# Will this change to a Trainium2 kernel pass its check?

The kernel runs 3 model parts in a row (qformer, siglip, santa) on the 8 cores of one Trainium2 chip. It is written with Tile and Bass and kept as a source tree under src/, which a build step joins into one file. The check builds it, runs it in the instruction-level simulator with the race detector on, and compares the outputs with a reference. The source before the change passes.

## The change

~~~diff
--- a/src/common/norm.py
+++ b/src/common/norm.py
@@ -46,12 +46,12 @@
         fill.pop(0)(s)
     pe.wait(a)
     a = pe.did(chain(nc, var, [(ones[:], sq[:, j, :]) for j in [*range(own), *range(twice)]]))
-    if fill:
-        fill.pop(0)(s)
     act.wait(a)
     a = act.did(nc.scalar.activation(rstd, var, ACT.Ln, scale=1.0 / (128 * n), bias=k.consts.eps(eps)))
     act.wait(a)
     a = act.did(nc.scalar.activation(rstd, rstd, ACT.Exp, scale=-0.5))
+    if fill:
+        fill.pop(0)(s)
     dve.wait(a, g)
     return out, dve.did(nc.vector.tensor_tensor(out, out, over(rstd, n), ALU.mult))
 
--- a/src/common/setup.py
+++ b/src/common/setup.py
@@ -17,6 +17,7 @@
         nc.vector.wait_ge(k.eye_sem, 16)
         s.dve.did(nc.vector.tensor_copy(c.ident[:], c.id32[:]))
         c.fill(k, s)
+        k.warm.fill(k, s)
         heads.zeros(k, s, p)
         s.pool.settle()
         s.pool.did(nc.gpsimd.memset(k.stack3.raw[:], 0.0))
--- /dev/null
+++ b/src/common/warm.py
@@ -0,0 +1,11 @@
+BANK = 7
+class Warm:
+    def __init__(self, put, dtype):
+        self.source = put("warm", [128, 512], dtype)
+    def fill(self, k, s):
+        s.pool.settle()
+        return s.pool.did(k.nc.gpsimd.memset(self.source[:], 1.0))
+def warm(k, n):
+    for _ in range(n):
+        k.nc.tensor.matmul(k.arena.bank(BANK), lhsT=k.consts.ones[:], rhs=k.warm.source[:], start=True, stop=True)
+
--- a/src/qformer/layer.py
+++ b/src/qformer/layer.py
@@ -3,32 +3,38 @@
 from src.common.lines import Section
 from src.common.matmul import blocks_of, fold
 from src.common.out_proj import project
+from src.common.warm import warm
 from src.qformer import cross_attention, heads, inputs, memory, residual, self_attention
 from src.qformer.plan import CROSS, MEMORY, SELF
 ALU = mybir.AluOpType
 BLOCKS = (128, 128, 128)
 def self_half(k, p):
     with Section(k, "q_self") as s:
+        warm(k, 8)
         marks = inputs.turn_x(k, s, p)
-        a = k.stack.turn(k, s, 7)
+        a = k.stack.turn(k, s, 6)
         for line in (s.act, s.dve, s.pool):
             line.wait(a)
         b = heads.mask_bias(k, s, p, "q_b_q", 0)
         s.act.wait(b)
         marks = self_attention.project(k, s, p, marks)
-        own = lambda s: inputs.turn_own(k, s, p, 7, a)
-        fill = [lambda s: memory.turn(k, s, p, own(s))]
+        fill = [lambda s: memory.turn(k, s, p, inputs.turn_own(k, s, p, 6, a))]
         self_attention.run(k, s, p, marks, fill)
     k.x.scatter("mix0", p.mix_got[0][:], p.mix_give[:])
-def out_half(k, p, n, w, names, before=None, fill=()):
-    with Section(k, f"q_out{n}") as s:
-        if before:
-            before(s)
-        ps, a = project(k, s, w, lambda c: p.mix_got[n][:, c, :], 8, 6, 0)
-        residual.close(k, s, p, ps, a, names, fill)
-    k.x.gather(f"x{n}", p.x_all[n][:], p.x_give[:].rearrange("p j t -> p (j t)"))
+def first_out(k, p):
+    with Section(k, "q_out0") as s:
+        keys = lambda b, *tiles: memory.keys(k, s, p, b, tiles)
+        keys(0, 0, 1)
+        ps, a = project(k, s, p.w_o, lambda c: p.mix_got[0][:, c, :], 8, 6, 0)
+        marks = []
+        def rest(s):
+            memory.keys_out(k, s, p, 0, marks[-1])
+            memory.keys_out(k, s, p, 1, keys(1, 0, 1, 2, 3))
+        fill = [lambda s: keys(0, 2), lambda s: marks.append(keys(0, 3)), rest]
+        residual.close(k, s, p, ps, a, ("q_g_a", "q_b_a", None), fill)
+    k.x.gather("x0", p.x_all[0][:], p.x_give[:].rearrange("p j t -> p (j t)"))
+    k.x.scatter("k", p.kT[:], p.k_give[:])
 def values(k, p):
-    k.x.scatter("k", p.kT[:], p.k_give[:])
     with Section(k, "q_values") as s:
         a = k.stack2.turn(k, s, 5)
         s.dve.wait(a)
@@ -48,15 +54,17 @@
         marks = down(k, s, p.w_down, p.hid, marks, 6, BLOCKS, p.y_give, (3, 4, 5))
         s.hand(p.y_give, *marks)
         k.stack3.turn(k, s, 6)
+        warm(k, 12)
     k.x.scatter("y", p.y_got[:], p.y_give[:])
-def first_out(k, p):
-    fill = [lambda s: memory.keys(k, s, p, 1, (0, 1)), lambda s: memory.keys(k, s, p, 1, (2, 3))]
-    out_half(k, p, 0, p.w_o, ("q_g_a", "q_b_a", None), lambda s: memory.keys(k, s, p, 0, range(4)), fill)
-    values(k, p)
 def second_out(k, p):
-    out_half(k, p, 1, p.w_co, ("q_g_c", "q_b_c", "q_b_down"))
+    with Section(k, "q_out1") as s:
+        warm(k, 8)
+        ps, a = project(k, s, p.w_co, lambda c: p.mix_got[1][:, c, :], 8, 6, 0)
+        fill = [lambda s: warm(k, 2), lambda s: warm(k, 3), lambda s: warm(k, 14)]
+        residual.close(k, s, p, ps, a, ("q_g_c", "q_b_c", "q_b_down"), fill)
+    k.x.gather("x1", p.x_all[1][:], p.x_give[:].rearrange("p j t -> p (j t)"))
 def close(k, s, p):
     ps = k.arena.bank(0)[:, 0:192]
     a = s.pe.did(fold(k.nc, k.consts.ident, ps, p.y_got))
-    return residual.close(k, s, p, ps.rearrange("p (j t) -> p j t", t=32), a, ("q_g_m", "q_b_m", None), end=True)
+    return residual.close(k, s, p, ps.rearrange("p (j t) -> p j t", t=32), a, ("q_g_m", "q_b_m", None), [lambda s: warm(k, 2), lambda s: warm(k, 3), lambda s: warm(k, 4)], end=True)
 
--- a/src/qformer/memory.py
+++ b/src/qformer/memory.py
@@ -4,24 +4,24 @@
 def starts(c):
     return c // 2 * 192 + c % 2 * 64
 def turn(k, s, p, free):
-    for bank, (lo, hi) in zip(MEMORY, ((0, 8), (8, 11))):
-        if lo:
-            s.pe.wait(free)
-        ps, ins = turn_blocks(k, [p.mem_nat[:, 128 * j : 128 * j + 128] for j in range(lo, hi)], bank, 128)
+    for lo, hi in ((0, 8), (8, 11)):
+        s.pe.wait(free)
+        ps, ins = turn_blocks(k, [p.mem_nat[:, 128 * j : 128 * j + 128] for j in range(lo, hi)], MEMORY[0], 128)
         a = s.pe.did(ins)
         s.act.wait(a)
-        s.act.did(k.nc.scalar.copy(p.memT[:, lo:hi, :], ps))
+        free = s.act.did(k.nc.scalar.copy(p.memT[:, lo:hi, :], ps))
 def keys(k, s, p, b, tiles):
     nc, ps = k.nc, k.arena.bank(MEMORY[b])
     for t in tiles:
         at, here = starts(4 * b + t), ps[:, 128 * t : 128 * t + 128]
         chain(nc, here, [(p.w_ck[:, j, at : at + 128], p.memT[:, j, :]) for j in range(11)], stop=False)
         ins = nc.tensor.matmul(here, lhsT=p.rows[:, at : 128 + at], rhs=k.consts.ones[0:1, :], start=False, stop=True)
-    if 3 in tiles:
-        a = s.pe.did(ins)
-        s.act.wait(a)
-        a = s.act.did(nc.scalar.copy(p.k_give[:, 4 * b : 4 * b + 4, :], ps.rearrange("p (s r) -> p s r", r=128)))
-        s.hand(MEMORY[b], a)
+    return s.pe.did(ins)
+def keys_out(k, s, p, b, ready):
+    s.act.wait(ready)
+    ps = k.arena.bank(MEMORY[b])
+    a = s.act.did(k.nc.scalar.copy(p.k_give[:, 4 * b : 4 * b + 4, :], ps.rearrange("p (s r) -> p s r", r=128)))
+    s.hand(MEMORY[b], a)
 def values(k, s, p):
     nc = k.nc
     for b, bank in enumerate(MEMORY):
--- a/src/qformer/plan.py
+++ b/src/qformer/plan.py
@@ -1,8 +1,8 @@
 from src.common.arena import BF, F32
 from src.common.attend import Rings
 SELF = Rings(rows=(0, 1), shifted=(2, 3), sums=(5,), outputs=(4,))
-CROSS = Rings(rows=(0, 1), shifted=(2, 3), sums=(5, 7), outputs=(4, 6))
-MEMORY = (6, 7)
+CROSS = Rings(rows=(0, 1), shifted=(2, 3), sums=(5,), outputs=(4, 6))
+MEMORY = (6, 5)
 class Plan:
     def __init__(self, m):
         p = m.early.put
--- a/src/santa/layer.py
+++ b/src/santa/layer.py
@@ -3,7 +3,7 @@
 def turn_keys(k, p):
     with Section(k, "t_keys") as s:
         s.pool.did(k.nc.gpsimd.memset(p.q_got[:, 8:16, :], 0.0))
-        keys.turn(k, s, p, (4, 5, 6, 7))
+        keys.turn(k, s, p, (3, 4, 5, 6))
 def attention_half(k, p):
     dma = k.v_row_sem
     with Section(k, "t_new") as s:
@@ -18,7 +18,7 @@
 def out_half(k, p):
     nc, ones, ident = k.nc, k.consts.ones, k.consts.ident
     with Section(k, "t_out") as s:
-        ps = k.arena.bank(7)[0:96, 0:256]
+        ps = k.arena.bank(0)[0:96, 0:256]
         nc.tensor.matmul(ps, lhsT=ones[0:1, 0:96], rhs=p.rows[:, 128:384], start=True, stop=False)
         res = p.res_got[:].rearrange("p c (b i) -> p (c b) i", i=2)
         for i in range(2):
--- a/src/schedule.py
+++ b/src/schedule.py
@@ -7,6 +7,7 @@
 from src.common.rows_out import natural, store
 from src.common.setup import more_vectors, setup
 from src.common.stream import Stream
+from src.common.warm import Warm
 from src.common.vectors import Columns, Stack
 from src.qformer import layer as qformer
 from src.qformer import load as qformer_load
@@ -43,7 +44,7 @@
         self.stack, self.stack2, self.stack3 = Stack(put, "stack", 21), Stack(put, "stack2", 40), Stack(put, "stack3", 100)
         columns = Columns(self.stack, self.stack2, self.stack3)
         self.col, self.wide = columns.col, columns.wide
-        self.stream = Stream(self)
+        self.stream, self.warm = Stream(self), Warm(put, BF)
         self.y0_all = self.nc.dram_tensor("y0_all", [256, 768], BF)
         self.y1_all = self.nc.dram_tensor("y1_all", [256, 1152], BF)
 def between(k, p, s):
--- a/src/siglip/attention.py
+++ b/src/siglip/attention.py
@@ -9,7 +9,7 @@
 def project(k, s, p):
     nc, pe = k.nc, s.pe
     marks = []
-    for i, bank in enumerate((4, 5, 6, 7)):
+    for i, bank in enumerate((4, 5, 6, 3)):
         ps = k.arena.bank(bank)[0:108, 0:256]
         a = pe.did(chain(nc, ps, [(p.w_qkv[:, j, i, :], blocks_of(p.x_all[0], 32, j)) for j in range(9)]))
         bias = k.col(f"s_pack{i}", parts=108)
--- a/src/siglip/layer.py
+++ b/src/siglip/layer.py
@@ -3,6 +3,7 @@
 from src.common.lines import Section
 from src.common.matmul import blocks_of, fold
 from src.common.out_proj import project
+from src.common.warm import warm
 from src.siglip import attention as heads
 from src.siglip import residual
 from src.siglip.config import FF_BLOCKS
@@ -13,6 +14,7 @@
 def attention(k, p):
     with Section(k, "s_attention") as s:
         heads.run(k, s, p)
+        warm(k, 10)
     k.x.scatter("s_mix", p.mix_got[:], p.mix_give[:])
 def out(k, p):
     with Section(k, "s_out") as s:
@@ -27,6 +29,7 @@
         marks = up(k, s, p.w_up, lambda j: blocks_of(p.x_all[1], 32, j), 9, FF_BLOCKS, lambda m: bias(k, m), p.hid, (0, 1, 2))
         marks = down(k, s, p.w_down, p.hid, marks, 9, FF_BLOCKS, p.y_give, (3, 4, 5, 6))
         s.hand(p.y_give, *marks)
+        warm(k, 12)
     k.x.scatter("s_y", p.y_got[:], p.y_give[:])
 def close(k, s, p):
     ps = k.arena.bank(0)[:, 0:288]
--- a/src/siglip/plan.py
+++ b/src/siglip/plan.py
@@ -1,6 +1,6 @@
 from src.common.arena import BF, F32
 from src.common.attend import Rings
-ATTEND = Rings(rows=(0, 1), shifted=(2, 3), sums=(5,), outputs=(6, 7))
+ATTEND = Rings(rows=(0, 1), shifted=(2, 3), sums=(5,), outputs=(6, 4))
 class Plan:
     def __init__(self, m):
         p = m.siglip.put
--- a/src/siglip/residual.py
+++ b/src/siglip/residual.py
@@ -1,5 +1,6 @@
 from concourse import mybir
 from src.common.norm import layer_norm, total
+from src.common.warm import warm
 ALU = mybir.AluOpType
 def enter(k, s, p, y0T, ready):
     nc, wide = k.nc, k.wide
@@ -11,7 +12,7 @@
         s.dve.did(nc.vector.tensor_tensor(p.xb[:, lo:hi, :], y0T[:, 0 : hi - lo, :], wide("s_b_o", 32, lo, hi), ALU.add))
 def middle(k, s, p, ps, ready):
     nc, wide = k.nc, k.wide
-    out, a = layer_norm(k, s, total(k, ps, p.xb, p.r), [ready], 9, 0, 32, 1e-6, lambda lo, hi: wide("s_g_m", 32, lo, hi), 1)
+    out, a = layer_norm(k, s, total(k, ps, p.xb, p.r), [ready], 9, 0, 32, 1e-6, lambda lo, hi: wide("s_g_m", 32, lo, hi), 1, [lambda s: warm(k, 2), lambda s: warm(k, 3), lambda s: warm(k, 14)])
     s.dve.wait(a)
     a = s.dve.did(nc.vector.tensor_tensor(p.x_give[:], out, wide("s_b_m", 32), ALU.add))
     s.hand(p.x_give, a)
~~~

## Review

The change moves PSUM banks, adds warm matmuls on bank 7 and reorders the memory keys. In what order does src/schedule.py run the sections, and where is the warm tile to be placed by put?

~~~text
$ cat -n src/schedule.py | sed -n '1,80p'
1	from src.common.arena import BF, F32, Arena
2	from src.common.attend import Scratch
3	from src.common.consts import Consts
4	from src.common.exchange import Exchanges
5	from src.common.lines import Section
6	from src.common.norm import Norm
7	from src.common.rows_out import natural, store
8	from src.common.setup import more_vectors, setup
9	from src.common.stream import Stream
10	from src.common.vectors import Columns, Stack
11	from src.qformer import layer as qformer
12	from src.qformer import load as qformer_load
13	from src.qformer.plan import Plan as QformerPlan
14	from src.santa import layer as santa
15	from src.santa import load as santa_load
16	from src.santa import residual as santa_residual
17	from src.santa.plan import Plan as SantaPlan
18	from src.siglip import layer as siglip
19	from src.siglip import load as siglip_load
20	from src.siglip import residual as siglip_residual
21	from src.siglip.pack import pack
22	from src.siglip.plan import Plan as SiglipPlan
23	NAMES = ("k", "v", "mix0", "x0", "mix1", "x1", "y", "y0", "s_x0", "s_mix", "s_x1", "s_y", "y1", "t_res", "t_h", "t_q", "t_mix", "t_y")
24	class Memory:
25	    def __init__(self, a):
26	        self.kept = a.region("kept", 25 * 1024)
27	        self.early = a.region("early", 42752)
28	        self.outs = a.region("outs", 24576)
29	        self.siglip = a.region("siglip", 29120)
30	        self.santa = a.region("santa", 24576)
31	        self.work = a.region("work", 62 * 1024)
32	        self.last = self.work.again(36 * 1024)
33	class State:
34	    def __init__(self, tc, ins, outs):
35	        self.tc, self.nc, self.ins, self.outs = tc, tc.nc, ins, outs
36	        self.arena = Arena(self.nc)
37	        self.memory = m = Memory(self.arena)
38	        put = m.kept.put
39	        self.sems = {n: tc.alloc_semaphore("line_" + n) for n in ("pe", "act", "dve", "pool")}
40	        self.eye_sem, self.setup_sem, self.v_row_sem = (tc.alloc_semaphore(n) for n in ("eye", "setup", "v_row"))
41	        self.vector_sems = [tc.alloc_semaphore(f"vectors{i}") for i in range(2)]
42	        self.consts, self.norm, self.attn = Consts(self, put), Norm(put), Scratch(put)
43	        self.stack, self.stack2, self.stack3 = Stack(put, "stack", 21), Stack(put, "stack2", 40), Stack(put, "stack3", 100)
44	        columns = Columns(self.stack, self.stack2, self.stack3)
45	        self.col, self.wide = columns.col, columns.wide
46	        self.stream = Stream(self)
47	        self.y0_all = self.nc.dram_tensor("y0_all", [256, 768], BF)
48	        self.y1_all = self.nc.dram_tensor("y1_all", [256, 1152], BF)
49	def between(k, p, s):
50	    with Section(k, "q_end") as sec:
51	        a = qformer.close(k, sec, p)
52	        siglip_residual.enter(k, sec, s, p.y0T, a)
53	    k.x.gather("s_x0", s.x_all[0][:], siglip.flat(s.x_give))
54	    natural(k, "y0_rows", p.y0T, p.y0, 6, (3,))
55	    k.x.gather_rows("y0", k.y0_all[:, :], p.y0[:])
56	def last(k, s, t):
57	    with Section(k, "s_end") as sec:
58	        santa_residual.enter(k, sec, t, s.y1T, siglip.close(k, sec, s))
59	    k.x.gather("t_h", t.h_all[:], siglip.flat(t.h_give))
60	    k.x.scatter("t_res", t.res_got[:], t.res_give[:].rearrange("p (s f) -> p s f", s=8))
61	    natural(k, "y1_rows", s.y1T, s.y1, 9, (4, 5))
62	    k.x.gather_rows("y1", k.y1_all[:, :], s.y1[:])
63	def run(tc, ins, outs):
64	    k = State(tc, ins, outs)
65	    m, st = k.memory, k.stream
66	    p, s, t = QformerPlan(m), SiglipPlan(m), SantaPlan(m)
67	    with tc.manual_schedule():
68	        k.x = Exchanges(k, NAMES, [*p.shared(), *s.shared(), *t.shared(), k.y0_all, k.y1_all])
69	        qformer_load.tokens(k, p, st)
70	        setup(k, p)
71	        pid = k.nc.sync.partition_id()
72	        qformer_load.first(k, p, st, pid)
73	        qformer.self_half(k, p)
74	        more_vectors(k, "vectors2", k.nc.scalar, k.vector_sems[0], k.stack2, qformer_load.later_vectors(k, p, k.stack2))
75	        st.after(p.mix_got[0])
76	        qformer_load.cross(k, p, st, pid)
77	        qformer.first_out(k, p)
78	        st.after(p.x_all[0])
79	        qformer_load.late(k, p, st)
80	        siglip_load.vectors(k, k.stack3)
~~~

Schedule.py line 38 sets put to the kept region. Lines 67 to 80 showed the order through first_out and the loading calls. What follows line 80, and which sections run last?

~~~text
$ cat -n src/schedule.py | sed -n '80,125p'
80	        siglip_load.vectors(k, k.stack3)
81	        more_vectors(k, "vectors3", k.nc.sync, k.vector_sems[1], k.stack3, santa_load.vectors(k, t, k.stack3))
82	        qformer.cross_half(k, p)
83	        st.after(p.mix_got[1])
84	        siglip_load.loads(k, s, st)
85	        qformer.second_out(k, p)
86	        st.after(p.x_all[1])
87	        siglip_load.ffn_weights(k, s, st, ("w_up",))
88	        qformer.ffn(k, p, lambda sec: pack(k, sec, s))
89	        st.after(p.y_got)
90	        siglip_load.out_weights(k, s, st)
91	        between(k, p, s)
92	        st.after(s.x_all[0])
93	        siglip_load.ffn_weights(k, s, st, ("w_down",))
94	        santa_load.cache(k, "k_past", t.k_nat, st)
95	        siglip.attention(k, s)
96	        st.after(s.mix_got)
97	        santa_load.cache(k, "v_past", t.v_nat, st)
98	        santa_load.loads(k, t, st, ("w_k",))
99	        siglip.out(k, s)
100	        santa.turn_keys(k, t)
101	        st.after(s.x_all[1])
102	        santa_load.loads(k, t, st, ("w_v", "w_q", "w_o"))
103	        siglip.ffn(k, s)
104	        last(k, s, t)
105	        store(k, k.outs[0], k.y0_all)
106	        santa.attention_half(k, t)
107	        store(k, k.outs[1], k.y1_all)
108	        santa.out_half(k, t)
109	        k.nc.sync.dma_start(out=outs[2].rearrange("b (s c) -> b s c", s=8), in_=t.y_all[:])
110	        k.x.close()
~~~

The change rewrites most of the section bodies in src/qformer/layer.py. What did the unchanged lines of that file do with banks, stacks and hands before the change?

~~~text
$ cat -n src/qformer/layer.py | sed -n '1,70p'
1	from concourse import mybir
2	from src.common.ffn import down, up
3	from src.common.lines import Section
4	from src.common.matmul import blocks_of, fold
5	from src.common.out_proj import project
6	from src.qformer import cross_attention, heads, inputs, memory, residual, self_attention
7	from src.qformer.plan import CROSS, MEMORY, SELF
8	ALU = mybir.AluOpType
9	BLOCKS = (128, 128, 128)
10	def self_half(k, p):
11	    with Section(k, "q_self") as s:
12	        marks = inputs.turn_x(k, s, p)
13	        a = k.stack.turn(k, s, 7)
14	        for line in (s.act, s.dve, s.pool):
15	            line.wait(a)
16	        b = heads.mask_bias(k, s, p, "q_b_q", 0)
17	        s.act.wait(b)
18	        marks = self_attention.project(k, s, p, marks)
19	        own = lambda s: inputs.turn_own(k, s, p, 7, a)
20	        fill = [lambda s: memory.turn(k, s, p, own(s))]
21	        self_attention.run(k, s, p, marks, fill)
22	    k.x.scatter("mix0", p.mix_got[0][:], p.mix_give[:])
23	def out_half(k, p, n, w, names, before=None, fill=()):
24	    with Section(k, f"q_out{n}") as s:
25	        if before:
26	            before(s)
27	        ps, a = project(k, s, w, lambda c: p.mix_got[n][:, c, :], 8, 6, 0)
28	        residual.close(k, s, p, ps, a, names, fill)
29	    k.x.gather(f"x{n}", p.x_all[n][:], p.x_give[:].rearrange("p j t -> p (j t)"))
30	def values(k, p):
31	    k.x.scatter("k", p.kT[:], p.k_give[:])
32	    with Section(k, "q_values") as s:
33	        a = k.stack2.turn(k, s, 5)
34	        s.dve.wait(a)
35	        s.dve.did(k.nc.vector.tensor_tensor(p.xb[:], p.xb[:], k.wide("q_b_co", 32), ALU.add))
36	        s.pool.wait(a)
37	        heads.mask_bias(k, s, p, "q_b_cq", 1)
38	        memory.values(k, s, p)
39	    k.x.scatter("v", p.v[:], p.v_give[:])
40	def cross_half(k, p):
41	    with Section(k, "q_cross") as s:
42	        cross_attention.run(k, s, p)
43	    k.x.scatter("mix1", p.mix_got[1][:], p.mix_give[:])
44	def ffn(k, p, beside):
45	    with Section(k, "q_ffn") as s:
46	        beside(s)
47	        marks = up(k, s, p.w_up, lambda j: blocks_of(p.x_all[1], 32, j), 6, BLOCKS, lambda m: k.col("q_b_up", m), p.hid, (0, 1, 2))
48	        marks = down(k, s, p.w_down, p.hid, marks, 6, BLOCKS, p.y_give, (3, 4, 5))
49	        s.hand(p.y_give, *marks)
50	        k.stack3.turn(k, s, 6)
51	    k.x.scatter("y", p.y_got[:], p.y_give[:])
52	def first_out(k, p):
53	    fill = [lambda s: memory.keys(k, s, p, 1, (0, 1)), lambda s: memory.keys(k, s, p, 1, (2, 3))]
54	    out_half(k, p, 0, p.w_o, ("q_g_a", "q_b_a", None), lambda s: memory.keys(k, s, p, 0, range(4)), fill)
55	    values(k, p)
56	def second_out(k, p):
57	    out_half(k, p, 1, p.w_co, ("q_g_c", "q_b_c", "q_b_down"))
58	def close(k, s, p):
59	    ps = k.arena.bank(0)[:, 0:192]
60	    a = s.pe.did(fold(k.nc, k.consts.ident, ps, p.y_got))
61	    return residual.close(k, s, p, ps.rearrange("p (j t) -> p j t", t=32), a, ("q_g_m", "q_b_m", None), end=True)
~~~

The change sends the memory turn twice through the first MEMORY bank and splits keys into keys and keys_out. What do the lines of src/qformer/memory.py show, values included?

~~~text
$ cat -n src/qformer/memory.py | sed -n '1,60p'
1	from src.common.matmul import chain
2	from src.common.turn import turn_blocks
3	from src.qformer.plan import MEMORY
4	def starts(c):
5	    return c // 2 * 192 + c % 2 * 64
6	def turn(k, s, p, free):
7	    for bank, (lo, hi) in zip(MEMORY, ((0, 8), (8, 11))):
8	        if lo:
9	            s.pe.wait(free)
10	        ps, ins = turn_blocks(k, [p.mem_nat[:, 128 * j : 128 * j + 128] for j in range(lo, hi)], bank, 128)
11	        a = s.pe.did(ins)
12	        s.act.wait(a)
13	        s.act.did(k.nc.scalar.copy(p.memT[:, lo:hi, :], ps))
14	def keys(k, s, p, b, tiles):
15	    nc, ps = k.nc, k.arena.bank(MEMORY[b])
16	    for t in tiles:
17	        at, here = starts(4 * b + t), ps[:, 128 * t : 128 * t + 128]
18	        chain(nc, here, [(p.w_ck[:, j, at : at + 128], p.memT[:, j, :]) for j in range(11)], stop=False)
19	        ins = nc.tensor.matmul(here, lhsT=p.rows[:, at : 128 + at], rhs=k.consts.ones[0:1, :], start=False, stop=True)
20	    if 3 in tiles:
21	        a = s.pe.did(ins)
22	        s.act.wait(a)
23	        a = s.act.did(nc.scalar.copy(p.k_give[:, 4 * b : 4 * b + 4, :], ps.rearrange("p (s r) -> p s r", r=128)))
24	        s.hand(MEMORY[b], a)
25	def values(k, s, p):
26	    nc = k.nc
27	    for b, bank in enumerate(MEMORY):
28	        ps = k.arena.bank(bank)[:, 0:384]
29	        chain(nc, ps, [(p.memT[:, j, :], p.w_cv[:, j, 384 * b : 384 * b + 384]) for j in range(11)], stop=False)
30	        a = s.pe.did(nc.tensor.matmul(ps, lhsT=k.consts.ones[0:1, :], rhs=p.rows[:, 768 + 384 * b : 1152 + 384 * b], start=False, stop=True))
31	        give = p.v_give[:].rearrange("p (j e) c -> p j e c", e=2)
32	        line, copy = (s.dve, nc.vector.tensor_copy) if b else (s.act, nc.scalar.copy)
33	        line.wait(a)
34	        for e in range(2):
35	            line.did(copy(give[:, 2 * b : 2 * b + 2, e, :], ps.rearrange("p (j c) -> p j c", c=192)[:, :, 64 * e : 64 * e + 128]))
~~~

The change drops the values call at the end of first_out. Schedule.py lines 73 to 82 name first_out and cross_half but no values call. What does src/qformer/cross_attention.py read, and does it call values or turn a stack itself?

~~~text
$ cat -n src/qformer/cross_attention.py | sed -n '1,50p'
1	from src.common.attend import attend
2	from src.common.matmul import blocks_of, chain
3	from src.qformer import heads
4	from src.qformer.config import SCALE
5	from src.qformer.plan import CROSS
6	def run(k, s, p):
7	    ps = k.arena.bank(5)[:, 0:256]
8	    a = s.pe.did(chain(k.nc, ps, [(p.w_cq[:, j, :], blocks_of(p.x_all[0], 32, j)) for j in range(6)]))
9	    marks = heads.queries(k, s, p, ps, a, "q_b_cq", 1)
10	    kT = p.kT[:].rearrange("p r c -> p (r c)")
11	    units = [(p.qz[:, u, :], kT, marks[u]) for u in range(3)]
12	    a = attend(k, s, units, 8, (lambda u, t: p.v[:, t, :], []), SCALE, CROSS, k.attn.views(3, 8), heads.finish(k, s, p))
13	    s.hand(p.mix_give, a)
~~~

Stack.turn appears with bank numbers in layer.py but its body has not been read. Which engine copies the bank into the columns in src/common/vectors.py, and what mark does it return?

~~~text
$ cat -n src/common/vectors.py | sed -n '1,50p'
1	from src.common.arena import BF, F32
2	from src.common.lines import Section
3	class Stack:
4	    def __init__(self, put, name, rows, dtype=BF):
5	        self.rows, self.used, self.at, self.parts = rows, 0, {}, []
6	        self.raw = put(name + "_raw", [rows, 128], dtype)
7	        self.cols = put(name + "_cols", [128, rows], F32)
8	    def add(self, name, src, rows, width=128, start=0, same_rows=False):
9	        if not same_rows:
10	            self.at[name] = (self.used, rows)
11	            self.used += rows
12	        r0 = self.at[name][0]
13	        assert self.used <= self.rows, name
14	        self.parts.append((self.raw[r0 : r0 + rows, start : start + width], src.rearrange("(r w) -> r w", w=width)))
15	    def turn(self, k, s, bank):
16	        ps = k.arena.bank(bank, BF)[:, 0 : self.rows]
17	        a = s.pe.did(k.nc.tensor.transpose(ps, self.raw[:], k.consts.ident[0 : self.rows, 0 : self.rows]))
18	        s.dve.wait(a)
19	        return s.dve.did(k.nc.vector.tensor_copy(self.cols[:], ps))
20	class Columns:
21	    def __init__(self, *stacks):
22	        self.stacks = stacks
23	    def find(self, name):
24	        return next((st.cols, *st.at[name]) for st in self.stacks if name in st.at)
25	    def col(self, name, i=0, parts=128, start=0):
26	        cols, c, _ = self.find(name)
27	        return cols[start : start + parts, c + i : c + i + 1]
28	    def wide(self, name, width, lo=0, hi=None):
29	        cols, c, rows = self.find(name)
30	        hi = rows if hi is None else hi
31	        return cols[:, c + lo : c + hi].unsqueeze(2).broadcast_to([128, hi - lo, width])
~~~

Layer.py line 55 is the call of values in qformer. Which calls of values or memory.values, which users of the kept region or of again, and which names of stack2 exist in src/?

~~~text
$ grep -rnE '[. ]values\(k|\.kept|\.again\(|Stream\(|def later_vectors|q_b_cq|q_b_co' src
src/schedule.py:26:        self.kept = a.region("kept", 25 * 1024)
src/schedule.py:32:        self.last = self.work.again(36 * 1024)
src/schedule.py:38:        put = m.kept.put
src/schedule.py:46:        self.stream = Stream(self)
src/qformer/layer.py:30:def values(k, p):
src/qformer/layer.py:35:        s.dve.did(k.nc.vector.tensor_tensor(p.xb[:], p.xb[:], k.wide("q_b_co", 32), ALU.add))
src/qformer/layer.py:37:        heads.mask_bias(k, s, p, "q_b_cq", 1)
src/qformer/layer.py:38:        memory.values(k, s, p)
src/qformer/layer.py:55:    values(k, p)
src/qformer/plan.py:15:        p = m.kept.put
src/qformer/memory.py:25:def values(k, s, p):
src/qformer/load.py:17:def later_vectors(k, p, stack):
src/qformer/load.py:19:    stack.add("q_b_cq", i["qformer_b_cq"][own_columns(k.act_pid)], 1)
src/qformer/cross_attention.py:9:    marks = heads.queries(k, s, p, ps, a, "q_b_cq", 1)
src/santa/plan.py:7:        p = m.kept.put
src/santa/plan.py:9:        p = m.outs.again().put
src/siglip/plan.py:10:        p = m.santa.again().put
src/siglip/plan.py:12:        self.w_o = m.early.again().put("s_w_o", [72, 16, 1152], BF)
src/siglip/plan.py:13:        p = m.kept.put
src/siglip/plan.py:16:        p = m.work.again().put
~~~

Stack.turn copies the bank on the DVE (vectors.py line 19) and returns that mark. How do queries, mask_bias and zeros in src/qformer/heads.py use the stack2 columns and the Pool counts?

~~~text
$ cat -n src/qformer/heads.py | sed -n '1,60p'
1	from concourse import mybir
2	ALU = mybir.AluOpType
3	ACT = mybir.ActivationFunctionType
4	def queries(k, s, p, ps, ready, name, which):
5	    nc, act, dve, col, m = k.nc, s.act, s.dve, k.col, k.col("mask")
6	    low, up = slice(0, 64), slice(64, 128)
7	    dve.wait(ready)
8	    a = dve.did(nc.vector.tensor_scalar(p.qz[low, 0, :], ps[low, 0:128], col(name, parts=64), None, ALU.add))
9	    act.wait(ready)
10	    b = act.did(nc.scalar.activation(p.qz[up, 1, :], ps[up, 128:256], ACT.Identity, bias=col(name, parts=64, start=64)))
11	    c = dve.did(nc.vector.tensor_scalar(p.qz[low, 2, :], ps[low, 128:256], col(name, parts=64), m[low, :], ALU.add, ALU.mult))
12	    bias = p.masked_bias[up, which : which + 1]
13	    d = act.did(nc.scalar.activation(p.qz[up, 2, :], ps[up, 0:128], ACT.Identity, bias=bias, scale=m[up, :]))
14	    return [a], [b], [c, d]
15	def zeros(k, s, p):
16	    for rows, u in ((slice(64, 128), 0), (slice(0, 64), 1)):
17	        s.pool.settle()
18	        s.pool.did(k.nc.gpsimd.memset(p.qz[rows, u, :], 0.0))
19	def mask_bias(k, s, p, name, which):
20	    s.pool.settle()
21	    return s.pool.did(k.nc.gpsimd.tensor_tensor(p.masked_bias[:, which : which + 1], k.col(name), k.col("mask"), ALU.mult))
22	def finish(k, s, p):
23	    nc, dve, m = k.nc, s.dve, k.col("mask")
24	    g = p.mix_give[:].rearrange("p s t -> p (s t)")
25	    def run(u, o, r, marks):
26	        dve.wait(*marks)
27	        if u < 2:
28	            rows = slice(64 * u, 64 * u + 64)
29	            return dve.did(nc.vector.tensor_tensor(g[rows, 128 * u : 128 * u + 128], o[rows, :], r[rows, :], ALU.mult))
30	        for rows, cols in ((slice(0, 64), slice(128, 256)), (slice(64, 128), slice(0, 128))):
31	            a = dve.did(nc.vector.scalar_tensor_tensor(g[rows, cols], o[rows, :], m[rows, :], r[rows, :], ALU.mult, ALU.mult))
32	        return a
33	    return run
~~~

The call in layer.py line 55 is the sole caller of values in src/ and the change deletes it, leaving q_cross to read stack2 columns (heads.py line 8). The function values is the place that copies into the stack2 columns and scatters p.v_give into p.v. Where do the libraries detect a read of memory that no instruction has written, in the scheduler or in the simulator?

~~~text
$ grep -rnE '[Uu]ninit|unwritten|never written|not written|before (it is |any |being )?writ|without (a )?writ|no writer|poison' lib/concourse
(library or docs, not printed)
~~~

The library grep pointed to an uninitialized-read switch in timeline_sim.py. The check for unwritten reads is likely in a Rust stub or the test harness of the library. Do the stubs or the Tile code tie an unwritten read to an error at scheduling or at simulation?

~~~text
$ grep -rnE 'check_uninitialized_reads|[Uu]ninitiali[sz]ed (read|SBUF|PSUM|memory|data)|reads? (of )?(uninit|unwritten)|[Rr]ead.*(never|before).*writ' lib/concourse
(library or docs, not printed)
~~~

The stack turn and turn_own in q_self now share bank 6, and turn_own takes mark a. What does src/qformer/inputs.py write and wait on, and which banks does turn_x take?

~~~text
$ cat -n src/qformer/inputs.py | sed -n '1,40p'
1	from concourse import mybir
2	from src.common.turn import turn_blocks
3	ALU = mybir.AluOpType
4	def turn_x(k, s, p):
5	    nc = k.nc
6	    xT = p.xT[:].rearrange("p j (c i) -> p j c i", i=32)
7	    marks = []
8	    for g, (rows, tokens, slots) in enumerate(((96, slice(0, 12), slice(0, 8)), (80, slice(12, 32), slice(0, 4)), (80, slice(12, 32), slice(4, 8)))):
9	        ps, ins = turn_blocks(k, [p.x_nat[g][:, 128 * j : 128 * j + 128] for j in range(6)], g, rows)
10	        a = s.pe.did(ins)
11	        line, copy = (s.act, nc.scalar.copy) if g == 1 else (s.dve, nc.vector.tensor_copy)
12	        line.wait(a)
13	        marks.append(line.did(copy(xT[:, :, slots, tokens], ps.rearrange("p j (c i) -> p j c i", c=slots.stop - slots.start))))
14	    return marks
15	def turn_own(k, s, p, bank, free):
16	    s.pe.wait(free)
17	    ps, ins = turn_blocks(k, [p.x_own[:, 128 * j : 128 * j + 128] for j in range(6)], bank, 32)
18	    a = s.pe.did(ins)
19	    s.dve.wait(a)
20	    return s.dve.did(k.nc.vector.tensor_tensor(p.xb[:], ps, k.wide("q_b_o", 32), ALU.add))
~~~

The file answered: turn_x takes banks 0 to 2 (inputs.py lines 8 and 9). The stub grep showed a simulator switch for uninitialized reads, on by default. The open question is whether the run meets the missing stack2 columns as a bad read, or is stopped earlier by Tile.

## Verdict

1. The change rewrites first_out and deletes layer.py line 55, the sole call of values found by the grep over src/; the schedule.py hunks add none.
2. Before, values turned stack2 into its columns (line 33), added q_b_co (35), wrote masked_bias column 1 (37), filled v_give (38) and scattered v into p.v (39).
3. Now schedule.py line 82 still runs q_cross. heads.queries line 8 reads column q_b_cq, a stack2 name (load.py line 19, schedule.py line 74), which Stack.turn alone writes (vectors.py line 19). masked_bias column 1 and p.v (cross_attention.py line 12) also lack their writers. This likely fires.
4. MEMORY bank 5 against stack2.turn on bank 5: memory.values would have no PE wait for the DVE copy, but the section no longer runs.
5. q_self bank 6: turn_own waits for the stack copy (inputs.py line 16), memory.turn for turn_own and then its own copy. This point is closed.
6. Warm matmuls after the last PE count on bank 7 and santa's bank moves remain open, weighed low.
7. Tile refusing the unwritten read, or the unused v exchange, stays open; the simulator's check for uninitialized reads is likely what reports it.

Forecast: bad read.

## The check

~~~text
tile_stack_qformer_siglip_santa.py: 42 modules, 1273 lines
E   concourse.bass_interp.WorkerFailure: Worker process crashed during simulation: 1 (exit code 1), 2 (exit code 1), 3 (exit code 1), 4 (exit code 1), 5 (exit code 1), 6 (exit code 1), 7 (exit code 1)
E   Worker 1 raised RuntimeError: Attempt to read data for sbuf tensor timed_kernel/stack2_cols_110 (id: 23) accessed memory that's uninitialized [len(self.mem_ids) = 108]
E   caused by RuntimeError: in instruction I-747: OpDebugInfo(OpDebugInfoData { op_name: None, tensorizer_id: None, filename: Some("tile_stack_qformer_siglip_santa.py"), lineno: Some(327), bass_funcname: Some("qformer_heads__queries"), kernel_name: Some("test_tile_stack_qformer_siglip_santa:timed_kernel"), 
E   (The other workers' errors are in this exception's `raised`, and on stderr.)
1 failed
~~~

## Finding the cause

The output names stack2_cols as uninitialized in qformer_heads__queries, the case that point 3 of the verdict gave. Which lines of the changed src/qformer/layer.py hold first_out and values now, and which bank does values turn in?

~~~text
$ cat -n src/qformer/layer.py | sed -n '10,70p'
10	BLOCKS = (128, 128, 128)
11	def self_half(k, p):
12	    with Section(k, "q_self") as s:
13	        warm(k, 8)
14	        marks = inputs.turn_x(k, s, p)
15	        a = k.stack.turn(k, s, 6)
16	        for line in (s.act, s.dve, s.pool):
17	            line.wait(a)
18	        b = heads.mask_bias(k, s, p, "q_b_q", 0)
19	        s.act.wait(b)
20	        marks = self_attention.project(k, s, p, marks)
21	        fill = [lambda s: memory.turn(k, s, p, inputs.turn_own(k, s, p, 6, a))]
22	        self_attention.run(k, s, p, marks, fill)
23	    k.x.scatter("mix0", p.mix_got[0][:], p.mix_give[:])
24	def first_out(k, p):
25	    with Section(k, "q_out0") as s:
26	        keys = lambda b, *tiles: memory.keys(k, s, p, b, tiles)
27	        keys(0, 0, 1)
28	        ps, a = project(k, s, p.w_o, lambda c: p.mix_got[0][:, c, :], 8, 6, 0)
29	        marks = []
30	        def rest(s):
31	            memory.keys_out(k, s, p, 0, marks[-1])
32	            memory.keys_out(k, s, p, 1, keys(1, 0, 1, 2, 3))
33	        fill = [lambda s: keys(0, 2), lambda s: marks.append(keys(0, 3)), rest]
34	        residual.close(k, s, p, ps, a, ("q_g_a", "q_b_a", None), fill)
35	    k.x.gather("x0", p.x_all[0][:], p.x_give[:].rearrange("p j t -> p (j t)"))
36	    k.x.scatter("k", p.kT[:], p.k_give[:])
37	def values(k, p):
38	    with Section(k, "q_values") as s:
39	        a = k.stack2.turn(k, s, 5)
40	        s.dve.wait(a)
41	        s.dve.did(k.nc.vector.tensor_tensor(p.xb[:], p.xb[:], k.wide("q_b_co", 32), ALU.add))
42	        s.pool.wait(a)
43	        heads.mask_bias(k, s, p, "q_b_cq", 1)
44	        memory.values(k, s, p)
45	    k.x.scatter("v", p.v[:], p.v_give[:])
46	def cross_half(k, p):
47	    with Section(k, "q_cross") as s:
48	        cross_attention.run(k, s, p)
49	    k.x.scatter("mix1", p.mix_got[1][:], p.mix_give[:])
50	def ffn(k, p, beside):
51	    with Section(k, "q_ffn") as s:
52	        beside(s)
53	        marks = up(k, s, p.w_up, lambda j: blocks_of(p.x_all[1], 32, j), 6, BLOCKS, lambda m: k.col("q_b_up", m), p.hid, (0, 1, 2))
54	        marks = down(k, s, p.w_down, p.hid, marks, 6, BLOCKS, p.y_give, (3, 4, 5))
55	        s.hand(p.y_give, *marks)
56	        k.stack3.turn(k, s, 6)
57	        warm(k, 12)
58	    k.x.scatter("y", p.y_got[:], p.y_give[:])
59	def second_out(k, p):
60	    with Section(k, "q_out1") as s:
61	        warm(k, 8)
62	        ps, a = project(k, s, p.w_co, lambda c: p.mix_got[1][:, c, :], 8, 6, 0)
63	        fill = [lambda s: warm(k, 2), lambda s: warm(k, 3), lambda s: warm(k, 14)]
64	        residual.close(k, s, p, ps, a, ("q_g_c", "q_b_c", "q_b_down"), fill)
65	    k.x.gather("x1", p.x_all[1][:], p.x_give[:].rearrange("p j t -> p (j t)"))
66	def close(k, s, p):
67	    ps = k.arena.bank(0)[:, 0:192]
68	    a = s.pe.did(fold(k.nc, k.consts.ident, ps, p.y_got))
69	    return residual.close(k, s, p, ps.rearrange("p (j t) -> p j t", t=32), a, ("q_g_m", "q_b_m", None), [lambda s: warm(k, 2), lambda s: warm(k, 3), lambda s: warm(k, 4)], end=True)
~~~

The failure ends in q_cross, before the santa sections run. Which banks and waits do the changed lines of src/santa/layer.py use in t_keys and t_out?

~~~text
$ cat -n src/santa/layer.py | sed -n '1,50p'
1	from src.common.lines import Section
2	from src.santa import attention, keys, projections
3	def turn_keys(k, p):
4	    with Section(k, "t_keys") as s:
5	        s.pool.did(k.nc.gpsimd.memset(p.q_got[:, 8:16, :], 0.0))
6	        keys.turn(k, s, p, (3, 4, 5, 6))
7	def attention_half(k, p):
8	    dma = k.v_row_sem
9	    with Section(k, "t_new") as s:
10	        projections.new_token(k, s, p, dma)
11	        s.counted(dma, 16 * 12, p.v_nat, p.v_new)
12	    with Section(k, "t_queries") as s:
13	        projections.queries(k, s, p)
14	    k.x.scatter("t_q", p.q_got[:, 0:8, :], p.q_give[:])
15	    with Section(k, "t_attention") as s:
16	        attention.run(k, s, p)
17	    k.x.gather("t_mix", p.mix_all[:], p.mix_give[:])
18	def out_half(k, p):
19	    nc, ones, ident = k.nc, k.consts.ones, k.consts.ident
20	    with Section(k, "t_out") as s:
21	        ps = k.arena.bank(0)[0:96, 0:256]
22	        nc.tensor.matmul(ps, lhsT=ones[0:1, 0:96], rhs=p.rows[:, 128:384], start=True, stop=False)
23	        res = p.res_got[:].rearrange("p c (b i) -> p (c b) i", i=2)
24	        for i in range(2):
25	            nc.tensor.matmul(ps[:, 128 * i : 128 * i + 128], lhsT=res[:, :, i], rhs=ident[:], start=False, stop=False)
26	        mix = p.mix_all[:].rearrange("p c (b h) -> p (c b) h", h=16)
27	        for h in range(16):
28	            ins = nc.tensor.matmul(ps, lhsT=mix[:, :, h], rhs=p.w_o[:, h, :], start=False, stop=h == 15)
29	        a = s.pe.did(ins)
30	        s.dve.wait(a)
31	        s.dve.did(nc.vector.tensor_copy(p.y[:], ps))
32	    k.x.gather("t_y", p.y_all[:], p.y[:])
~~~

t_out takes bank 0 (src/santa/layer.py line 21); t_new calls projections.new_token (line 10), and t_attention calls attention.run (line 16). Which banks does src/santa/attention.py use beside those of the warm matmuls on bank 7?

~~~text
$ cat -n src/santa/attention.py | sed -n '1,60p'
1	from concourse import mybir
2	from src.common.matmul import chain
3	from src.santa.config import SCALE
4	from src.santa.keys import TILES
5	ALU = mybir.AluOpType
6	ACT = mybir.ActivationFunctionType
7	def run(k, s, p):
8	    nc, ones, ident = k.nc, k.consts.ones, k.consts.ident
9	    pe, act, dve = s.pe, s.act, s.dve
10	    maxes, recip = k.attn.maxes, k.attn.recip[:, 0:192]
11	    q = lambda b, n: p.q_got[:].rearrange("p r (h b) -> p (r h) b", b=12)[:, 0:n, b]
12	    turned = []
13	    for u in range(3):
14	        ps = k.arena.bank(u)[:, 0:321]
15	        for i in range(4):
16	            b = 4 * u + i
17	            ins = nc.tensor.matmul(ps[32 * i : 32 * i + 32, :], lhsT=q(b, 32), rhs=p.kT[:, b, :], start=True, stop=True)
18	        a = pe.did(ins)
19	        dve.wait(a)
20	        top = maxes[:, u : u + 1]
21	        a = dve.did(nc.vector.tensor_reduce(top, ps, mybir.AxisListType.X, ALU.max))
22	        dve.wait(a)
23	        heads = ident[:].rearrange("p (b h) -> p b h", h=32)[:, :, 0:16]
24	        out = p.diag[:, u, :].rearrange("p (b h) -> p b h", h=16)
25	        turned.append(dve.did(nc.vector.tensor_scalar(out, heads, top, -1.0, ALU.mult, ALU.mult)))
26	    both = k.arena.bank(3)[:, 0:384].rearrange("p (i c) -> p i c", i=2)
27	    tiles = [(both[:, 0, :], 0, 128), (both[:, 1, :], 128, 128), (k.arena.bank(4)[0:65, 0:192], 256, 65)]
28	    for u in range(3):
29	        pe.wait(turned[u])
30	        for t, (ps, at, rows) in enumerate(tiles):
31	            nc.tensor.matmul(ps[:, 64 * u : 64 * u + 64], lhsT=ones[:, 0:rows], rhs=p.diag[:, u, :], start=u == 0 and t != 1, stop=False)
32	            for b in range(4 * u, 4 * u + 4):
33	                last = b == 11 and t
34	                ins = nc.tensor.matmul(ps[:, 16 * b : 16 * b + 16], lhsT=p.kT[:, b, at : at + rows], rhs=q(b, 16), start=False, stop=bool(last))
35	            if u == 2 and t:
36	                a = pe.did(ins)
37	                act.wait(a)
38	                out, src = (p.pT[:, 0:2, :], both) if t == 1 else (p.pT[0:65, 2, :], ps)
39	                a = act.did(nc.scalar.activation(out, src, ACT.Exp, scale=SCALE))
40	    pe.wait(a)
41	    total, o = k.arena.bank(5)[:, 0:192], k.arena.bank(6)[:, 0:192]
42	    a = pe.did(chain(nc, total, [(ones[0:rows, :], p.pT[0:rows, i, :]) for i, _, rows in TILES]))
43	    dve.wait(a)
44	    r = dve.did(nc.vector.reciprocal(recip, total))
45	    for b in range(12):
46	        here = slice(16 * b, 16 * b + 16)
47	        ins = chain(nc, o[:, here], [(p.v_nat[0:rows, b, i, :], p.pT[0:rows, i, here]) for i, _, rows in TILES])
48	    a = pe.did(ins)
49	    dve.wait(a, r)
50	    a = dve.did(nc.vector.tensor_tensor(p.mix_give[:], o, recip, ALU.mult))
51	    s.hand(p.mix_give, a)
~~~

The sections s_attention and s_ffn also gained warm matmuls at their ends, and s_out gained them as fills of its layer_norm. What does the changed src/siglip/layer.py do before and after them, and which banks do its other sections take?

~~~text
$ cat -n src/siglip/layer.py | sed -n '1,45p'
1	from concourse import mybir
2	from src.common.ffn import down, up
3	from src.common.lines import Section
4	from src.common.matmul import blocks_of, fold
5	from src.common.out_proj import project
6	from src.common.warm import warm
7	from src.siglip import attention as heads
8	from src.siglip import residual
9	from src.siglip.config import FF_BLOCKS
10	from src.siglip.plan import ATTEND
11	ALU = mybir.AluOpType
12	def flat(t):
13	    return t[:].rearrange("p j t -> p (j t)")
14	def attention(k, p):
15	    with Section(k, "s_attention") as s:
16	        heads.run(k, s, p)
17	        warm(k, 10)
18	    k.x.scatter("s_mix", p.mix_got[:], p.mix_give[:])
19	def out(k, p):
20	    with Section(k, "s_out") as s:
21	        got = p.mix_got[:].rearrange("p c (h t) -> p (c h) t", h=2)
22	        ps, a = project(k, s, p.w_o, lambda c: got[:, c, :], 16, 9, 0)
23	        residual.middle(k, s, p, ps, a)
24	    k.x.gather("s_x1", p.x_all[1][:], flat(p.x_give))
25	def bias(k, m):
26	    return k.col("s_b_up", m) if m < 4 else k.col("s_b_up4", parts=26)
27	def ffn(k, p):
28	    with Section(k, "s_ffn") as s:
29	        marks = up(k, s, p.w_up, lambda j: blocks_of(p.x_all[1], 32, j), 9, FF_BLOCKS, lambda m: bias(k, m), p.hid, (0, 1, 2))
30	        marks = down(k, s, p.w_down, p.hid, marks, 9, FF_BLOCKS, p.y_give, (3, 4, 5, 6))
31	        s.hand(p.y_give, *marks)
32	        warm(k, 12)
33	    k.x.scatter("s_y", p.y_got[:], p.y_give[:])
34	def close(k, s, p):
35	    ps = k.arena.bank(0)[:, 0:288]
36	    a = s.pe.did(fold(k.nc, k.consts.ident, ps, p.y_got))
37	    ps = ps.rearrange("p (j t) -> p j t", t=32)
38	    def tokens(lo, hi):
39	        s.dve.wait(a)
40	        return s.dve.did(k.nc.vector.tensor_tensor(p.y1T[:, :, lo:hi], ps[:, :, lo:hi], p.xb[:, :, lo:hi], ALU.add))
41	    return tokens
~~~

The sections t_new and t_queries call the santa projections (src/santa/layer.py lines 10 and 13). Which banks does src/santa/projections.py take, and which waits stand there?

~~~text
$ cat -n src/santa/projections.py | sed -n '1,45p'
1	from concourse import mybir
2	from src.common.matmul import blocks_of, chain
3	ALU = mybir.AluOpType
4	ACT = mybir.ActivationFunctionType
5	def new_token(k, s, p, dma):
6	    nc, pe = k.nc, s.pe
7	    ps = k.arena.bank(2)[:, 0:12]
8	    a = pe.did(chain(nc, ps, [(p.w_k[:, j, :], p.h_give[:, j, :]) for j in range(16)]))
9	    s.dve.wait(a)
10	    s.dve.did(nc.vector.tensor_scalar(p.kT[:, :, 320], ps, k.col("t_b_k"), None, ALU.add))
11	    ps = k.arena.bank(3)[0:12, 0:128]
12	    chain(nc, ps, [(p.h_give[:, j, :], p.w_v[:, j, :]) for j in range(16)], stop=False)
13	    a = pe.did(nc.tensor.matmul(ps, lhsT=k.consts.ones[0:1, 0:12], rhs=p.rows[:, 0:128], start=False, stop=True))
14	    s.act.wait(a)
15	    a = s.act.did(nc.scalar.copy(p.v_new[:], ps))
16	    nc.sync.wait_ge(a[0].sem, a[1])
17	    for b in range(12):
18	        nc.sync.dma_start(out=p.v_nat[64:65, b, 2, :], in_=p.v_new[b : b + 1, :]).then_inc(dma, 16)
19	def queries(k, s, p):
20	    nc = k.nc
21	    marks = []
22	    for h in range(2):
23	        ps = k.arena.bank(4 + h)[:, 0:96]
24	        a = s.pe.did(chain(nc, ps, [(p.w_q[:, j, 128 * h : 128 * h + 128], blocks_of(p.h_all, 12, j)) for j in range(16)]))
25	        out, src = p.q_give[:, :, 12 * h : 12 * h + 12], ps.rearrange("p (c b) -> p c b", b=12)
26	        bias = k.col("t_b_q", h)
27	        if h:
28	            s.act.wait(a)
29	            marks.append(s.act.did(nc.scalar.activation(out, src, ACT.Identity, bias=bias)))
30	        else:
31	            s.dve.wait(a)
32	            marks.append(s.dve.did(nc.vector.tensor_scalar(out, src, bias, None, ALU.add)))
33	    s.hand(p.q_give, *marks)
~~~

The output of the check was printed in short form. Do the first lines of check.log name any further message, such as a race reported before the uninitialized read?

~~~text
$ cat -n check.log | sed -n '1,40p'
1	INFO:   [tile-sched] seeded slot tags at schedule_block entry: 0
2	INFO: coresim phase load the stock activation tables: 0.21s wall, 0.21s cpu in this process
3	INFO: coresim shared blob: 0.03GiB/core x 8 cores = 0.25GiB (poisoned at alloc) less 0.15GiB of inputs used in place; top mems: siglip_w_o=0.00GiB, qformer_w_cv=0.00GiB, qformer_w_ck=0.00GiB, siglip_w_up=0.00GiB, siglip_w_down=0.00GiB, qformer_w_v=0.00GiB, qformer_w_q=0.00GiB, qformer_w_o=0.00GiB; the run needs 0.1GiB (extra 0.0GiB), 0.1GiB fits
4	INFO: coresim phase allocate and poison shared mems (91 mems): 0.02s wall, 0.05s cpu in this process
5	INFO: forking 8 workers one after another
6	Worker: 1, cores: [0]
7	Worker: 2, cores: [1]
8	Worker: 3, cores: [2]
9	Worker: 4, cores: [3]
10	Worker: 5, cores: [4]
11	Worker: 6, cores: [5]
12	Worker: 7, cores: [6]
13	Worker: 8, cores: [7]
14	INFO: coresim phase fork 8 workers: 0.05s wall, 0.04s cpu in this process
15	INFO: coresim phase copy 0.0 GB of inputs into 8 cores (0.2 GB used in place): 0.01s wall, 0.01s cpu in this process
16	Worker 3 failed:
17	RuntimeError: in instruction I-747: OpDebugInfo(OpDebugInfoData { op_name: None, tensorizer_id: None, filename: Some("tile_stack_qformer_siglip_santa.py"), lineno: Some(327), bass_funcname: Some("qformer_heads__queries"), kernel_name: Some("test_tile_stack_qformer_siglip_santa:timed_kernel"), ant_traceback: Some("  File \"test_sim_stack_qformer_siglip_santa.py\", line 1161, in test_tile_stack_qformer_siglip_santa\n    _rtest()\n  File \"test_sim_stack_qformer_siglip_santa.py\", line 867, in test_tile_stack_qformer_siglip_santa\n    _ret = tile_stack_qformer_siglip_santa_kernel(tc, ins, outs)\n  File \"src/main.py:13, in tile_stack_qformer_siglip_santa_kernel\n    schedule__run(tc, ins, outs)\n  File \"src/schedule.py:83, in schedule__run\n    qformer_layer__cross_half(k, p)\n  File
33	RuntimeError: Attempt to read data for sbuf tensor timed_kernel/stack2_cols_110 (id: 23) accessed memory that's uninitialized [len(self.mem_ids) = 108]
34	Worker 2 failed:
[cut]
~~~

The lines of check.log that were read name the same uninitialized read and no race. The changed layer.py shows values at line 37 turning stack2 in bank 5, which MEMORY now also holds. Does a restored call, with the turn moved to bank 4, let the kernel pass?

The message names stack2_cols, read uninitialized in heads.queries, reached from schedule.py line 83 (cross_half). The columns of stack2 are written by Stack.turn (vectors.py line 19), called for stack2 in values (layer.py line 39). The change folded the old out_half into first_out (lines 24 to 36) and dropped the old last line, values(k, p), so q_values is never traced; masked_bias column 1, v_give and p.v lose their writers too. Restoring the call alone would open a second fault of the change: MEMORY is now (6, 5), and memory.values writes bank 5 on PE with no wait for the DVE copy of stack2 from bank 5. The patch therefore restores the call and turns stack2 in bank 4, which no line of q_values takes.

~~~diff
--- a/src/qformer/layer.py
+++ b/src/qformer/layer.py
@@ -34,9 +34,10 @@
         residual.close(k, s, p, ps, a, ("q_g_a", "q_b_a", None), fill)
     k.x.gather("x0", p.x_all[0][:], p.x_give[:].rearrange("p j t -> p (j t)"))
     k.x.scatter("k", p.kT[:], p.k_give[:])
+    values(k, p)
 def values(k, p):
     with Section(k, "q_values") as s:
-        a = k.stack2.turn(k, s, 5)
+        a = k.stack2.turn(k, s, 4)
         s.dve.wait(a)
         s.dve.did(k.nc.vector.tensor_tensor(p.xb[:], p.xb[:], k.wide("q_b_co", 32), ALU.add))
         s.pool.wait(a)
~~~

The kernel likely passes: stack2_cols, masked_bias, p.xb and p.v regain their writers before q_cross, bank 4 keeps the stack turn apart from memory.values on banks 6 and 5, and the warm matmuls stay. The remaining risk is a race on bank 7 or on a reordered norm fill.

~~~text
tile_stack_qformer_siglip_santa.py: 42 modules, 1274 lines
Relative error of output 0 in the simulator: 3.462e-03
Relative error of output 1 in the simulator: 4.529e-03
Relative error of output 2 in the simulator: 5.235e-03
1 passed
~~~

The fix was run again with one part left out at a time (lines of the changed kernel):
- src/qformer/layer.py:37: needed; without it: E   concourse.bass_interp.WorkerFailure: Worker process crashed during simulation: 3 (exit code 1), 4 (exit code 1), 5 (exit code 1), 6 (exit code 1), 7 (exit code 1), 8 (exit code 1)
- src/qformer/layer.py:39: needed; without it: E   concourse.bass_interp.WorkerRaceCondition: Worker process crashed during simulation: 1 (exit code 1), 2 (exit code 1), 3 (exit code 1), 4 (exit code 1), 5 (exit code 1), 6 (exit code 1), 7 (exit c

## Why

The change rewrote first_out in src/qformer/layer.py and dropped its last line, values(k, p), the sole call of values in src/. Section q_values was therefore not traced, and the Stack.turn that writes stack2_cols was missing; the first run stopped in heads.queries, reached from cross_half, on that tile as uninitialized. With the call restored and the turn moved to bank 4, the check passed. With the turn left in bank 5, it ended in WorkerRaceCondition; the printed message is cut off before it names a bank. The source fits a conflict on bank 5: MEMORY became (6, 5), and memory.values writes that bank on PE without waiting for the DVE copy in Stack.turn. In these runs, q_values traced before q_cross, with its stack turn in a bank outside MEMORY, held; dropping the call or sharing the bank failed.

Read before the verdict: src/schedule.py:1-80, src/schedule.py:80-125, src/qformer/layer.py:1-70, src/qformer/memory.py:1-60, src/qformer/cross_attention.py:1-50, src/common/vectors.py:1-50, src/qformer/heads.py:1-60, src/qformer/inputs.py:1-40.
